# Will this change to a Trainium2 kernel pass its check?

The kernel runs 3 model parts in a row (whispd, granmoe, helium) on the 8 cores of one Trainium2 chip. It is written with Tile and Bass and kept as a source tree under src/, which a build step joins into one file. The check builds it, runs it in the instruction-level simulator with the race detector on, and compares the outputs with a reference. The source before the change passes.

## The change

~~~diff
--- a/src/common/prenorm.py
+++ b/src/common/prenorm.py
@@ -49,10 +49,9 @@
     for c in range(3, 6):
         src = k.pb[bank + 1][:, (c - 3) * rows : (c - 2) * rows]
         k.act.activation(out=out[:, c, :], in_=src, func=FN.Identity, scale=gain[:, c : c + 1], bias=bias[:, c : c + 1]).then_inc(k.sem(name + ".hi"), 1)
-def residual(k, name, tile, gain, bias, bank, out, meanwhile):
+def residual(k, name, tile, gain, bias, bank, out):
     statistics(k, name, [tile])
     normalize_banks(k, name, tile)
-    meanwhile()
     transposed(k, name, 1, gain, bias, bank, out, [[(name + ".dve", 5), (name + ".act", 3)]])
 ORDER = (0, 3, 1, 4, 2, 5)
 def ready(k, engine, name, c):
--- a/src/common/softmax.py
+++ b/src/common/softmax.py
@@ -1,4 +1,4 @@
-from src.common.kinds import FN, FREE, MAX, MUL
+from src.common.kinds import ADD, FN, FREE, MAX, MUL
 def negated_max(dve, out, scores):
     return dve.tensor_reduce(out=out, in_=scores, axis=FREE, op=MAX, negate=True)
 def max_row(pe, out, negated, ident):
@@ -6,10 +6,11 @@
     return pe.matmul(out, lhsT=negated, rhs=ident[0:rows, 0:rows], start=True, stop=True, skip_group_check=True)
 def weights(act, out, shifted, scale):
     return act.activation(out=out, in_=shifted, func=FN.Exp, scale=scale)
-def divide(dve, out, mixed, inverse, sem, at):
+def divide(dve, out, mixed, inverse, sem, at, bias):
     rows, heads, wide = mixed.shape
-    dve.reciprocal(out=inverse, in_=mixed[:, :, wide - 1]).then_inc(sem, 1)
+    e = wide - 1
+    dve.reciprocal(out=inverse, in_=mixed[:, :, e]).then_inc(sem, 1)
     dve.wait_ge(sem, at + 1)
-    by_head = inverse.rearrange("p (h o) -> p h o", o=1).broadcast_to([rows, heads, wide - 1])
-    return dve.tensor_tensor(out=out, in0=mixed[:, :, 0 : wide - 1], in1=by_head, op=MUL).then_inc(sem, 1)
+    for h in range(heads):
+        dve.scalar_tensor_tensor(out=out[:, h, :], in0=mixed[:, h, 0:e], scalar=inverse[:, h : h + 1], in1=bias[:, e * h : e * h + e], op0=MUL, op1=ADD).then_inc(sem, 1)
 
--- a/src/common/warm.py
+++ b/src/common/warm.py
@@ -1,7 +1,4 @@
 def spin(k, count, bank=7):
-    for _ in range(0):
+    for _ in range(count):
         k.pe.matmul(k.ps[bank][:, 0:128], lhsT=k.t.ident[:], rhs=k.t.ident[:], start=True, stop=True, skip_group_check=True)
-def spin_beside(k, count, bank, first):
-    for _ in range(0):
-        k.pe.matmul(k.ps[bank][0:96, first : first + 128], lhsT=k.t.ident[:, 0:96], rhs=k.t.ident[:], start=False, stop=True, skip_group_check=True)
 
--- a/src/schedule.py
+++ b/src/schedule.py
@@ -31,7 +31,6 @@
 def whispd(k, index):
     t = k.t
     k.pe.wait_ge(k.sem("consts.pool"), 1)
-    warm.spin(k, 40)
     wait(k, k.pe, ("vec.kv", 32), ("consts.dve", 2))
     norms.statistics(k, index)
     biases.emit(k, 0)
@@ -54,30 +53,27 @@
             cross_kv.piece(k, i // 4)
     qkv.emit(k, index)
     self_attn.scores(k)
-    warm.spin(k, 6)
     self_attn.maxima(k)
     self_attn.shift(k)
-    warm.spin(k, 8)
     self_attn.mix(k)
-    warm.spin(k, 8)
     self_attn.turned(k)
-    out_proj.gather(k, "heads", t.mix_t, t.mix_all, ("self.dve", 5))
+    out_proj.gather(k, "heads", t.mix_t, t.mix_all, ("self.dve", 7))
     out_proj.seed_x(k, index)
     norms.other_gains(k)
     cross_q.seed(k)
-    warm.spin(k, 24)
+    warm.spin(k, 14)
     out_proj.project(k, "heads", index, "wo", 2, t.mix_all)
-    norms.before_cross(k, meanwhile=lambda: warm.spin(k, 30))
+    norms.before_cross(k)
     cross_q.emit(k, index)
     out_proj.seed_bias(k)
     cross_attn.emit(k)
     cross_attn.finish(k)
     out_proj.gather(k, "heads2", t.mix_t2, t.mix_all2, ("cross.mix_t", 1))
     mlp.seed(k)
-    warm.spin(k, 30, bank=3)
+    warm.spin(k, 18, bank=3)
     consts.emit_folds(k)
     out_proj.project(k, "heads2", index, "wco", 6, t.mix_all2)
-    norms.before_mlp(k, meanwhile=lambda: warm.spin(k, 30, bank=3))
+    norms.before_mlp(k)
     tables.gelu(k)
     mlp.up(k, index)
     mlp.quarter(k)
@@ -91,7 +87,6 @@
     exchange.blank_elsewhere(k, k.t.y0_rest, k.t.y1, k.t.y2)
     for n in range(3):
         cache.keys(k, n, index)
-    warm.spin(k, 16, bank=4)
     granmoe_tokens.turned(k)
     granmoe_tokens.factor(k)
     tables.silu(k)
@@ -100,10 +95,10 @@
     combine.part(k)
 def helium(k, index):
     tables.logs(k)
-    warm.spin(k, 36, bank=3)
+    warm.spin(k, 26, bank=3)
     combine.scatter_helium(k)
     combine.gather_helium(k)
-    warm.spin(k, 36, bank=4)
+    warm.spin(k, 28, bank=4)
     helium_tokens.emit(k)
     combine.scattered(k)
     helium_qkv.project(k, index)
@@ -111,11 +106,10 @@
     attend.scores(k)
     attend.soft(k)
     combine.output(k)
-    warm.spin(k, 16, bank=4)
     attend.turned(k)
     attend.mix(k, index)
     output.residual(k)
-    warm.spin(k, 30, bank=7)
+    warm.spin(k, 12, bank=7)
     output.emit(k, index)
 def settle(k):
     exchange.landed(k, k.pool, "meet")
--- a/src/whispd/cross_attn.py
+++ b/src/whispd/cross_attn.py
@@ -1,5 +1,5 @@
 from concourse import mybir
-from src.common import exchange, softmax, warm
+from src.common import exchange, softmax
 from src.common.kinds import FREE
 from src.common.matmul import chain
 from src.common.order import wait
@@ -52,53 +52,40 @@
     if h == HEADS - 1:
         last.then_inc(k.sem("cross.pv"), 1)
 def emit(k):
-    idle = lambda n: warm.spin(k, n, bank=6)
-    beside = lambda n: warm.spin_beside(k, n, 6, 256)
-    wait(k, k.pe, ("kv.out", 18))
-    idle(10)
+    wait(k, k.pe, ("kv.keys", 12), ("kv.vals", 6))
     scores(k, 0)
     scores(k, 1)
-    idle(5)
     scores(k, 2)
-    idle(6)
     scores(k, 3)
-    idle(6)
     max_row(k, 0)
     row_copy(k, 0)
     scores(k, 4)
-    idle(5)
     shifted(k, 0, 0)
     scores(k, 5)
     shifted(k, 0, 1)
-    idle(5)
     shifted(k, 0, 2)
     scores(k, 6)
-    idle(5)
     max_row(k, 1)
     row_copy(k, 1)
     scores(k, 7)
-    idle(4)
     shifted(k, 1, 0)
     scores(k, 8)
     mix(k, 0)
     shifted(k, 1, 1)
-    beside(5)
     shifted(k, 1, 2)
     max_row(k, 2)
     row_copy(k, 2)
     mix(k, 1)
     shifted(k, 2, 0)
     shifted(k, 2, 1)
-    beside(6)
     shifted(k, 2, 2)
-    beside(5)
     mix(k, 2)
 def finish(k):
     t = k.t
     wait(k, k.dve, ("cross.pv", 1))
     mixed = k.ps[6][0:ROWS, 0 : HEADS * WIDE].rearrange("q (h e) -> q h e", h=HEADS)
-    softmax.divide(k.dve, t.mixed[:].rearrange("q (h e) -> q h e", h=HEADS), mixed, t.inverse[:], k.sem("cross.div"), 0)
-    wait(k, k.pe, ("cross.div", 2))
+    softmax.divide(k.dve, t.mixed[:].rearrange("q (h e) -> q h e", h=HEADS), mixed, t.inverse[:], k.sem("cross.div"), 0, t.v_bias[0:ROWS, 0, :])
+    wait(k, k.pe, ("cross.div", 4))
     turn(k.pe, [(k.pb[2][0:32, j * 96 : j * 96 + 96], t.mixed[:, j:192:6]) for j in range(6)], t.ident).then_inc(k.sem("cross.turned"), 1)
     wait(k, k.dve, ("cross.turned", 1))
     k.dve.tensor_copy(out=t.mix_t2[:], in_=k.pb[2][0:32, 0:576]).then_inc(k.sem("cross.mix_t"), 1)
--- a/src/whispd/cross_kv.py
+++ b/src/whispd/cross_kv.py
@@ -1,5 +1,4 @@
 from src.common import exchange
-from src.common.kinds import ADD
 from src.common.matmul import chain
 from src.common.order import wait
 from src.common.stream import need
@@ -16,7 +15,7 @@
     turn(k.pe, [(k.pb[7][:, c * 128 : c * 128 + 128], t.mem[:, i, c:768:6]) for c in range(6)], t.ident).then_inc(k.sem("kv.turned"), 1)
 def lifted(k, i):
     t = k.t
-    wait(k, k.act, ("kv.turned", i + 1), ("kv.pe", max(i - 1, 0)))
+    wait(k, k.act, ("kv.turned", i + 1), ("kv.pv", max(i - 1, 0)))
     k.act.copy(out=t.mem_t[:, i % 2], in_=k.pb[7][:, 0:768].rearrange("p (c r) -> p c r", c=6)).then_inc(k.sem("kv.mem_t"), 1)
 def products(k, i, index):
     t, ps, mem_t = k.t, k.ps[5 + i % 2], k.t.mem_t[:, i % 2]
@@ -24,19 +23,22 @@
         need(k, k.pe, index, "wck.0")
         need(k, k.pe, index, "wcv.0")
         wait(k, k.pe, ("bias.dve", 3))
-    wait(k, k.pe, ("kv.out", max(3 * i - 3, 0)), ("kv.mem_t", i + 1))
+    wait(k, k.pe, ("kv.keys", max(2 * i - 2, 0)), ("kv.mem_t", i + 1))
     for n, (out, cols) in enumerate(pair_and_third(ps, 128)):
-        chain(k.pe, out, [(t.wck[:, c, cols], mem_t[:, c, :]) for c in range(6)], opens=n == 0)
-    chain(k.pe, ps[:, 256:448], [(mem_t[:, c, :], t.wcv[:, c, :]) for c in range(6)]).then_inc(k.sem("kv.pe"), 1)
+        last = chain(k.pe, out, [(t.wck[:, c, cols], mem_t[:, c, :]) for c in range(6)], opens=n == 0)
+    last.then_inc(k.sem("kv.pk"), 1)
+    wait(k, k.pe, ("kv.vals", max(i - 1, 0)))
+    chain(k.pe, k.ps[i % 2][:, 0:192], [(mem_t[:, c, :], t.wcv[:, c, :]) for c in range(6)], opens=True).then_inc(k.sem("kv.pv"), 1)
 def copies(k, i):
-    t, ps, out = k.t, k.ps[5 + i % 2], k.sem("kv.out")
-    wait(k, k.dve, ("kv.pe", i + 1))
-    biases.keys_out(k, t.keys_c[0:E, i], ps, 0, 128, out)
-    by_head = lambda ap: ap.rearrange("r (h e) -> r h e", h=HEADS)
-    k.dve.tensor_tensor(out=t.values_c[:, i, :, 0:E], in0=by_head(ps[:, 256:448]), in1=by_head(t.v_bias[:, 0, :]), op=ADD).then_inc(out, 1)
+    t = k.t
+    wait(k, k.dve, ("kv.pk", i + 1))
+    biases.keys_out(k, t.keys_c[0:E, i], k.ps[5 + i % 2], 0, 128, k.sem("kv.keys"))
+    wait(k, k.act, ("kv.pv", i + 1))
+    by_head = k.ps[i % 2][:, 0:192].rearrange("r (h e) -> r h e", h=HEADS)
+    k.act.copy(out=t.values_c[:, i, :, 0:E], in_=by_head).then_inc(k.sem("kv.vals"), 1)
 def piece(k, n):
     t, (lo, hi) = k.t, PIECES[n]
-    wait(k, k.pool, ("kv.out", 3 * hi))
+    wait(k, k.pool, ("kv.keys", 2 * hi), ("kv.vals", hi))
     flat = lambda ap: ap.rearrange("p i h e -> p (i h e)")
     exchange.across_halves(k, f"kv.in{n}", [
         (flat(t.keys_c[0:E, OWN + lo : OWN + hi]), flat(t.keys_c[0:E, lo:hi])),
--- a/src/whispd/cross_q.py
+++ b/src/whispd/cross_q.py
@@ -5,7 +5,7 @@
 from src.whispd.config import B_CQ, E
 from src.whispd.qkv import pair_and_third
 def seed(k):
-    wait(k, k.pe, ("vec.cross", 64), ("self.dve", 5))
+    wait(k, k.pe, ("vec.cross", 64), ("self.dve", 7))
     for i, (out, cols) in enumerate(pair_and_third(k.ps[4], 96)):
         row(k.pe, out, k.t.rows[0:1, B_CQ + cols.start : B_CQ + cols.stop], k.t.ones[0:1, 0:96], opens=i == 0)
 def emit(k, index):
--- a/src/whispd/handover.py
+++ b/src/whispd/handover.py
@@ -17,7 +17,7 @@
     t = k.t
     wait(k, k.pool, ("mlp.part", 2))
     exchange.within_half(k, "slices", lambda g, member: (t.slices[OWN * g : OWN * g + OWN], t.part[OWN * member : OWN * member + OWN]))
-    warm.spin(k, 24, bank=4)
+    warm.spin(k, 14, bank=4)
     exchange.landed(k, k.pe, "slices", 32)
     wait(k, k.pe, ("consts.dve", 7))
     for bank, lo, hi in HALVES:
--- a/src/whispd/norms.py
+++ b/src/whispd/norms.py
@@ -25,8 +25,8 @@
     k.dve.tensor_copy(out=k.t.gains[:, 12:36], in_=k.t.gains_in[:, 12:36]).then_inc(k.sem("gains.dve"), 1)
     k.dve.wait_ge(k.sem("gains.dve"), 2)
     k.act.wait_ge(k.sem("gains.dve"), 2)
-def before_cross(k, meanwhile):
-    prenorm.residual(k, "ln_c", residual(k, "heads"), _of(k, c.GAIN_C), _of(k, c.BIAS_C), 2, k.t.h_t[:, :, 0:96], meanwhile)
-def before_mlp(k, meanwhile):
-    prenorm.residual(k, "ln_m", residual(k, "heads2"), _of(k, c.GAIN_M), _of(k, c.BIAS_M), 2, k.t.h_t[:, :, 0:96], meanwhile)
+def before_cross(k):
+    prenorm.residual(k, "ln_c", residual(k, "heads"), _of(k, c.GAIN_C), _of(k, c.BIAS_C), 2, k.t.h_t[:, :, 0:96])
+def before_mlp(k):
+    prenorm.residual(k, "ln_m", residual(k, "heads2"), _of(k, c.GAIN_M), _of(k, c.BIAS_M), 2, k.t.h_t[:, :, 0:96])
 
--- a/src/whispd/qkv.py
+++ b/src/whispd/qkv.py
@@ -1,4 +1,4 @@
-from src.common.kinds import ADD, ds
+from src.common.kinds import ds
 from src.common.matmul import chain, row
 from src.common.order import wait
 from src.common.stream import need
@@ -34,8 +34,6 @@
     k.act.copy(out=t.queries[0:E, 1, :], in_=ps[4][E : 2 * E, mine]).then_inc(act, 1)
     wait(k, k.dve, ("qkv.pe", 2), ("bias.dve", 6))
     biases.keys_out(k, t.keys[0:E], ps[2], 1, 192, dve)
-    k.dve.wait_ge(k.sem("qkv.pe"), 3)
-    by_head = lambda ap, j: ap.rearrange("r (j h e) -> r j h e", j=j, h=3)
-    wide = by_head(t.v_bias[0:ROWS, 1, :], 1).broadcast_to([ROWS, 2, 3, E])
-    k.dve.tensor_tensor(out=t.values[:, :, :, 0:E], in0=by_head(ps[3][0:ROWS, 0:384], 2), in1=wide, op=ADD).then_inc(dve, 1)
+    k.act.wait_ge(k.sem("qkv.pe"), 3)
+    k.act.copy(out=t.values[:, :, :, 0:E], in_=ps[3][0:ROWS, 0:384].rearrange("r (j h e) -> r j h e", j=2, h=3)).then_inc(act, 1)
 
--- a/src/whispd/self_attn.py
+++ b/src/whispd/self_attn.py
@@ -23,7 +23,7 @@
     softmax.negated_max(k.dve, t.neg[:, 0:2], ps[4][0:ROWS, 0:384].rearrange("q (h r) -> q h r", h=2)).then_inc(dve, 1)
     k.dve.wait_ge(done, 2)
     softmax.negated_max(k.dve, t.neg[:, 2:3], ps[2][0:ROWS, 0:192]).then_inc(dve, 1)
-    wait(k, pe, ("qkv.dve", 3), ("self.dve", 2))
+    wait(k, pe, ("qkv.act", 3), ("self.dve", 2))
     for h in range(HEADS):
         last = softmax.max_row(pe, ps[3][E : E + 1, h * 96 : h * 96 + 96], t.neg[:, h : h + 1], t.ident)
     last.then_inc(done, 1)
@@ -54,10 +54,10 @@
     last.then_inc(done, 1)
     k.dve.wait_ge(done, 6)
     mixed = ps[3][0:ROWS, 0 : HEADS * WIDE].rearrange("q (h e) -> q h e", h=HEADS)
-    softmax.divide(k.dve, t.mixed[:].rearrange("q (h e) -> q h e", h=HEADS), mixed, t.inverse[:], k.sem("self.dve"), 2)
+    softmax.divide(k.dve, t.mixed[:].rearrange("q (h e) -> q h e", h=HEADS), mixed, t.inverse[:], k.sem("self.dve"), 2, t.v_bias[0:ROWS, 1, :])
 def turned(k):
     t, done = k.t, k.sem("self.pe")
-    wait(k, k.pe, ("self.dve", 4))
+    wait(k, k.pe, ("self.dve", 6))
     turn(k.pe, [(k.pb[4][0:32, j * 96 : j * 96 + 96], t.mixed[:, j:192:6]) for j in range(6)], t.ident).then_inc(done, 1)
     k.dve.wait_ge(done, 7)
     k.dve.tensor_copy(out=t.mix_t[:], in_=k.pb[4][0:32, 0:576]).then_inc(k.sem("self.dve"), 1)
~~~

## Review

The diff moves the value bias from the keys/values copies into softmax.divide, renames semaphores and puts cross values in banks 0 and 1. Which order do the whispd steps have in schedule.py, and where do the kv copies stand?

~~~text
$ cat -n src/schedule.py | sed -n '1,80p'
1	from src.common import consts, exchange, stream, tables, vectors, warm
2	from src.common.order import wait
3	from src.granmoe import combine, experts
4	from src.granmoe import loads as granmoe_loads
5	from src.granmoe import tokens as granmoe_tokens
6	from src.helium import attend, cache, output
7	from src.helium import loads as helium_loads
8	from src.helium import qkv as helium_qkv
9	from src.helium import tokens as helium_tokens
10	from src.whispd import biases, cross_attn, cross_kv, cross_q, handover, loads, mlp, norms, out_proj, qkv, self_attn
11	def emit(k):
12	    early, late = granmoe_loads.weights(k)
13	    every = loads.weights(k) + early + helium_loads.cached_keys(k) + late + helium_loads.weights(k)
14	    index = {load.name: i for i, load in enumerate(every)}
15	    enter(k, every)
16	    whispd(k, index)
17	    granmoe(k, index)
18	    helium(k, index)
19	    settle(k)
20	def enter(k, every):
21	    vectors.fetch(k, k.sp, "kv", loads.group(k, "kv"))
22	    stream.issue(k, every)
23	    tables.logs(k)
24	    k.locate()
25	    consts.emit(k)
26	    exchange.meet(k)
27	    for name in ("gain", "qkv", "cross", "mlp"):
28	        vectors.fetch(k, k.pool, name, loads.group(k, name))
29	    vectors.fetch(k, k.pool, "granmoe", granmoe_loads.vectors(k))
30	    vectors.fetch(k, k.pool, "helium", helium_loads.vectors(k))
31	def whispd(k, index):
32	    t = k.t
33	    k.pe.wait_ge(k.sem("consts.pool"), 1)
34	    warm.spin(k, 40)
35	    wait(k, k.pe, ("vec.kv", 32), ("consts.dve", 2))
36	    norms.statistics(k, index)
37	    biases.emit(k, 0)
38	    norms.normalize(k)
39	    cross_kv.turned(k, 0, index)
40	    cross_kv.lifted(k, 0)
41	    for i in range(cross_kv.OWN):
42	        if i + 1 < cross_kv.OWN:
43	            cross_kv.turned(k, i + 1, index)
44	            cross_kv.lifted(k, i + 1)
45	        cross_kv.products(k, i, index)
46	        cross_kv.copies(k, i)
47	        if i == 2:
48	            norms.turn_in(k)
49	        if i == 4:
50	            wait(k, k.pe, ("vec.qkv", 48), ("ln_a.hi", 3))
51	            qkv.seed(k)
52	            biases.emit(k, 1)
53	        if i in (3, 5):
54	            cross_kv.piece(k, i // 4)
55	    qkv.emit(k, index)
56	    self_attn.scores(k)
57	    warm.spin(k, 6)
58	    self_attn.maxima(k)
59	    self_attn.shift(k)
60	    warm.spin(k, 8)
61	    self_attn.mix(k)
62	    warm.spin(k, 8)
63	    self_attn.turned(k)
64	    out_proj.gather(k, "heads", t.mix_t, t.mix_all, ("self.dve", 5))
65	    out_proj.seed_x(k, index)
66	    norms.other_gains(k)
67	    cross_q.seed(k)
68	    warm.spin(k, 24)
69	    out_proj.project(k, "heads", index, "wo", 2, t.mix_all)
70	    norms.before_cross(k, meanwhile=lambda: warm.spin(k, 30))
71	    cross_q.emit(k, index)
72	    out_proj.seed_bias(k)
73	    cross_attn.emit(k)
74	    cross_attn.finish(k)
75	    out_proj.gather(k, "heads2", t.mix_t2, t.mix_all2, ("cross.mix_t", 1))
76	    mlp.seed(k)
77	    warm.spin(k, 30, bank=3)
78	    consts.emit_folds(k)
79	    out_proj.project(k, "heads2", index, "wco", 6, t.mix_all2)
80	    norms.before_mlp(k, meanwhile=lambda: warm.spin(k, 30, bank=3))
~~~

The diff replaces the old kv.pe and kv.out counts in cross_kv.py. What order and what banks do the loads, turns, lifts, products and copies of the cross keys and values have?

~~~text
$ cat -n src/whispd/cross_kv.py | sed -n '1,60p'
1	from src.common import exchange
2	from src.common.kinds import ADD
3	from src.common.matmul import chain
4	from src.common.order import wait
5	from src.common.stream import need
6	from src.common.transpose import turn
7	from src.whispd import biases
8	from src.whispd.config import E, HEADS
9	from src.whispd.qkv import pair_and_third
10	OWN = 6
11	PIECES = ((0, 4), (4, 6))
12	def turned(k, i, index):
13	    t = k.t
14	    need(k, k.pe, index, f"mem.{(0, 1, 1, 3, 3, 3)[i]}")
15	    wait(k, k.pe, ("kv.mem_t", i))
16	    turn(k.pe, [(k.pb[7][:, c * 128 : c * 128 + 128], t.mem[:, i, c:768:6]) for c in range(6)], t.ident).then_inc(k.sem("kv.turned"), 1)
17	def lifted(k, i):
18	    t = k.t
19	    wait(k, k.act, ("kv.turned", i + 1), ("kv.pe", max(i - 1, 0)))
20	    k.act.copy(out=t.mem_t[:, i % 2], in_=k.pb[7][:, 0:768].rearrange("p (c r) -> p c r", c=6)).then_inc(k.sem("kv.mem_t"), 1)
21	def products(k, i, index):
22	    t, ps, mem_t = k.t, k.ps[5 + i % 2], k.t.mem_t[:, i % 2]
23	    if i == 0:
24	        need(k, k.pe, index, "wck.0")
25	        need(k, k.pe, index, "wcv.0")
26	        wait(k, k.pe, ("bias.dve", 3))
27	    wait(k, k.pe, ("kv.out", max(3 * i - 3, 0)), ("kv.mem_t", i + 1))
28	    for n, (out, cols) in enumerate(pair_and_third(ps, 128)):
29	        chain(k.pe, out, [(t.wck[:, c, cols], mem_t[:, c, :]) for c in range(6)], opens=n == 0)
30	    chain(k.pe, ps[:, 256:448], [(mem_t[:, c, :], t.wcv[:, c, :]) for c in range(6)]).then_inc(k.sem("kv.pe"), 1)
31	def copies(k, i):
32	    t, ps, out = k.t, k.ps[5 + i % 2], k.sem("kv.out")
33	    wait(k, k.dve, ("kv.pe", i + 1))
34	    biases.keys_out(k, t.keys_c[0:E, i], ps, 0, 128, out)
35	    by_head = lambda ap: ap.rearrange("r (h e) -> r h e", h=HEADS)
36	    k.dve.tensor_tensor(out=t.values_c[:, i, :, 0:E], in0=by_head(ps[:, 256:448]), in1=by_head(t.v_bias[:, 0, :]), op=ADD).then_inc(out, 1)
37	def piece(k, n):
38	    t, (lo, hi) = k.t, PIECES[n]
39	    wait(k, k.pool, ("kv.out", 3 * hi))
40	    flat = lambda ap: ap.rearrange("p i h e -> p (i h e)")
41	    exchange.across_halves(k, f"kv.in{n}", [
42	        (flat(t.keys_c[0:E, OWN + lo : OWN + hi]), flat(t.keys_c[0:E, lo:hi])),
43	        (flat(t.values_c[:, OWN + lo : OWN + hi]), flat(t.values_c[:, lo:hi])),
44	    ])
~~~

The diff turns the self-attention wait on qkv.dve 3 into one on qkv.act 3 and renumbers the waits for self.dve. Which engine order and which counts does self-attention rely on?

~~~text
$ cat -n src/whispd/self_attn.py | sed -n '1,65p'
1	from src.common import softmax
2	from src.common.kinds import ds
3	from src.common.matmul import chain
4	from src.common.order import wait
5	from src.common.transpose import turn
6	from src.whispd.config import E, HEADS, ROWS, SCALE, WIDE
7	SHIFTED = (4, 2)
8	def scores(k):
9	    t, ps, pe = k.t, k.ps, k.pe
10	    ident = t.ident[0:ROWS, 0:ROWS]
11	    wait(k, pe, ("consts.pool", 5), ("qkv.act", 2), ("qkv.dve", 2))
12	    for bank, heads in ((4, (0, 1)), (2, (2,))):
13	        n = len(heads)
14	        wide = t.mask[:, ds(k.at.pe_mask, 192)].rearrange("q (o r) -> q o r", o=1).broadcast_to([ROWS, n, 192])
15	        chain(pe, ps[bank][0:ROWS, 0 : n * 192].rearrange("q (h r) -> q h r", h=n), [(ident, wide)], opens=True)
16	        for i, h in enumerate(heads):
17	            last = chain(pe, ps[bank][0:ROWS, i * 192 : i * 192 + 192], [(t.queries[0:E, h, :], t.keys[0:E, h, :])])
18	        last.then_inc(k.sem("self.pe"), 1)
19	def maxima(k):
20	    t, ps, pe = k.t, k.ps, k.pe
21	    done, dve = k.sem("self.pe"), k.sem("self.dve")
22	    k.dve.wait_ge(done, 1)
23	    softmax.negated_max(k.dve, t.neg[:, 0:2], ps[4][0:ROWS, 0:384].rearrange("q (h r) -> q h r", h=2)).then_inc(dve, 1)
24	    k.dve.wait_ge(done, 2)
25	    softmax.negated_max(k.dve, t.neg[:, 2:3], ps[2][0:ROWS, 0:192]).then_inc(dve, 1)
26	    wait(k, pe, ("qkv.dve", 3), ("self.dve", 2))
27	    for h in range(HEADS):
28	        last = softmax.max_row(pe, ps[3][E : E + 1, h * 96 : h * 96 + 96], t.neg[:, h : h + 1], t.ident)
29	    last.then_inc(done, 1)
30	    k.act.wait_ge(done, 3)
31	    k.act.copy(out=t.queries[E : E + 1], in_=ps[3][E : E + 1, 0:288].rearrange("e (h q) -> e h q", h=3)).then_inc(k.sem("self.act"), 1)
32	def shift(k):
33	    t, ps, pe = k.t, k.ps, k.pe
34	    done = k.sem("self.pe")
35	    strip = t.mask_t[:].rearrange("r j q -> r (j q)")
36	    for j, bank in enumerate(SHIFTED):
37	        hidden = strip[:, ds(k.at.pe_mask + 96 * j, 96)].rearrange("r (o q) -> r o q", o=1).broadcast_to([ROWS, HEADS, 96])
38	        chain(pe, ps[bank][0:ROWS, 0:288].rearrange("r (h q) -> r h q", h=3), [(t.ident[0:ROWS, 0:ROWS], hidden)], opens=True)
39	    wait(k, pe, ("self.act", 1))
40	    for j, bank in enumerate(SHIFTED):
41	        for h in range(HEADS):
42	            last = chain(pe, ps[bank][0:ROWS, h * 96 : h * 96 + 96], [(t.keys[:, h, j * 96 : j * 96 + 96], t.queries[:, h, :])])
43	        last.then_inc(done, 1)
44	        k.act.wait_ge(done, 4 + j)
45	        softmax.weights(k.act, t.probs[:, j, :], ps[bank][0:ROWS, 0:288], SCALE).then_inc(k.sem("self.act"), 1)
46	def mix(k):
47	    t, ps, pe = k.t, k.ps, k.pe
48	    done = k.sem("self.pe")
49	    wait(k, pe, ("consts.dve", 3))
50	    for j in range(2):
51	        wait(k, pe, ("self.act", 2 + j))
52	        for h in range(HEADS):
53	            last = chain(pe, ps[3][0:ROWS, h * WIDE : h * WIDE + WIDE], [(t.probs[:, j, h * 96 : h * 96 + 96], t.values[:, j, h, :])], opens=j == 0 and h == 0)
54	    last.then_inc(done, 1)
55	    k.dve.wait_ge(done, 6)
56	    mixed = ps[3][0:ROWS, 0 : HEADS * WIDE].rearrange("q (h e) -> q h e", h=HEADS)
57	    softmax.divide(k.dve, t.mixed[:].rearrange("q (h e) -> q h e", h=HEADS), mixed, t.inverse[:], k.sem("self.dve"), 2)
58	def turned(k):
59	    t, done = k.t, k.sem("self.pe")
60	    wait(k, k.pe, ("self.dve", 4))
61	    turn(k.pe, [(k.pb[4][0:32, j * 96 : j * 96 + 96], t.mixed[:, j:192:6]) for j in range(6)], t.ident).then_inc(done, 1)
62	    k.dve.wait_ge(done, 7)
63	    k.dve.tensor_copy(out=t.mix_t[:], in_=k.pb[4][0:32, 0:576]).then_inc(k.sem("self.dve"), 1)
~~~

The diff moves the self values copy in qkv.py from one engine to another. Which queries, keys and values copies increment qkv.act and qkv.dve, and in which order?

~~~text
$ cat -n src/whispd/qkv.py | sed -n '1,60p'
1	from src.common.kinds import ADD, ds
2	from src.common.matmul import chain, row
3	from src.common.order import wait
4	from src.common.stream import need
5	from src.whispd import biases
6	from src.whispd.config import B_Q, E, ROWS
7	def pair_and_third(bank, n):
8	    return ((bank[:, 0:n], slice(0, 2 * E)), (bank[0:E, n : 2 * n], slice(2 * E, 3 * E)))
9	def seed(k):
10	    wait(k, k.pe, ("vec.qkv", 48), ("consts.dve", 2))
11	    for i, (out, cols) in enumerate(pair_and_third(k.ps[4], 192)):
12	        row(k.pe, out, k.t.rows[0:1, B_Q + cols.start : B_Q + cols.stop], k.t.ones[0:1, 0:192], opens=i == 0)
13	def emit(k, index):
14	    t, ps, pe = k.t, k.ps, k.pe
15	    done = k.sem("qkv.pe")
16	    wait(k, pe, ("ln_a.lo", 3), ("ln_a.hi", 3))
17	    for bank, name in ((4, "wq"), (2, "wk")):
18	        need(k, pe, index, name + ".0")
19	        for i, (out, cols) in enumerate(pair_and_third(ps[bank], 192)):
20	            last = chain(pe, out, [(getattr(t, name)[:, c, cols], t.h_t[:, c, :]) for c in range(6)], opens=bank == 2 and i == 0)
21	        last.then_inc(done, 1)
22	    need(k, pe, index, "wv.0")
23	    wait(k, pe, ("bias.dve", 6))
24	    for j in range(2):
25	        last = chain(pe, ps[3][0:ROWS, j * 192 : j * 192 + 192], [(t.h_t[:, c, j * 96 : j * 96 + 96], t.wv[:, c, :]) for c in range(6)], opens=j == 0)
26	    last.then_inc(done, 1)
27	    copies(k)
28	def copies(k):
29	    t, ps, act, dve = k.t, k.ps, k.sem("qkv.act"), k.sem("qkv.dve")
30	    k.act.wait_ge(k.sem("qkv.pe"), 1)
31	    mine = ds(k.at.act_rows, 96)
32	    both = ps[4][0:E, 0:384].rearrange("e (h q) -> e h q", h=2)
33	    k.act.copy(out=t.queries[0:E, 0:3:2, :], in_=both[:, :, mine]).then_inc(act, 1)
34	    k.act.copy(out=t.queries[0:E, 1, :], in_=ps[4][E : 2 * E, mine]).then_inc(act, 1)
35	    wait(k, k.dve, ("qkv.pe", 2), ("bias.dve", 6))
36	    biases.keys_out(k, t.keys[0:E], ps[2], 1, 192, dve)
37	    k.dve.wait_ge(k.sem("qkv.pe"), 3)
38	    by_head = lambda ap, j: ap.rearrange("r (j h e) -> r j h e", j=j, h=3)
39	    wide = by_head(t.v_bias[0:ROWS, 1, :], 1).broadcast_to([ROWS, 2, 3, E])
40	    k.dve.tensor_tensor(out=t.values[:, :, :, 0:E], in0=by_head(ps[3][0:ROWS, 0:384], 2), in1=wide, op=ADD).then_inc(dve, 1)
~~~

The diff also replaces the cross-attention wait on kv.out. Which banks does cross attention use, and what orders its scores and its mixes after the values?

~~~text
$ cat -n src/whispd/cross_attn.py | sed -n '1,80p'
1	from concourse import mybir
2	from src.common import exchange, softmax, warm
3	from src.common.kinds import FREE
4	from src.common.matmul import chain
5	from src.common.order import wait
6	from src.common.transpose import turn
7	from src.whispd.config import E, HEADS, ROWS, SCALE, TILES, WIDE
8	ROUNDS = 3
9	RING = 2
10	SHIFTED = (5, 7)
11	def scores(k, r):
12	    t, (h, j) = k.t, divmod(r, ROUNDS)
13	    bank = k.ps[2 + r % RING]
14	    if r == 0:
15	        wait(k, k.pe, ("cq.act", 2))
16	    if r in (1, 2):
17	        exchange.landed(k, k.pe, f"kv.in{r - 1}", 16)
18	    if r >= RING:
19	        before, step = divmod(r - RING, ROUNDS)
20	        wait(k, k.pe, ("cross.max", 4 * before + step + 1))
21	    chain(k.pe, bank[0:ROWS, :].rearrange("q (i r) -> q i r", i=4), [(t.queries_c[0:E, h, :], t.keys_c[0:E, 4 * j : 4 * j + 4, h, :])], opens=True).then_inc(k.sem("cross.s"), 1)
22	    k.dve.wait_ge(k.sem("cross.s"), r + 1)
23	    softmax.negated_max(k.dve, t.neg9[:, r : r + 1], bank[0:ROWS, :]).then_inc(k.sem("cross.max"), 1)
24	    if j == ROUNDS - 1:
25	        k.dve.wait_ge(k.sem("cross.max"), 4 * h + 3)
26	        k.dve.tensor_reduce(out=t.neg[:, h : h + 1], in_=t.neg9[:, 3 * h : 3 * h + 3], axis=FREE, op=mybir.AluOpType.min).then_inc(k.sem("cross.max"), 1)
27	def max_row(k, h):
28	    t = k.t
29	    wait(k, k.pe, ("cross.max", 4 * h + 4), ("cross.row", h))
30	    src = k.ps[4][E : E + 1, h * 96 : h * 96 + 96]
31	    softmax.max_row(k.pe, src, t.neg[:, h : h + 1], t.ident).then_inc(k.sem("cross.r"), 1)
32	def row_copy(k, h):
33	    k.act.wait_ge(k.sem("cross.r"), h + 1)
34	    k.act.copy(out=k.t.queries_c[E : E + 1, h, :], in_=k.ps[4][E : E + 1, h * 96 : h * 96 + 96]).then_inc(k.sem("cross.row"), 1)
35	def shifted(k, h, j):
36	    t, u = k.t, ROUNDS * h + j
37	    bank = k.ps[SHIFTED[u % 2]]
38	    wait(k, k.pe, ("cross.exp", u - 1) if u >= 2 else ("kv.mem_t", 6))
39	    wait(k, k.pe, ("cross.row", h + 1))
40	    for i in range(4):
41	        last = k.pe.matmul(bank[:, i * 96 : i * 96 + 96], lhsT=t.keys_c[:, 4 * j + i, h, :], rhs=t.queries_c[:, h, :], start=i == 0, stop=True, skip_group_check=True)
42	    last.then_inc(k.sem("cross.st"), 1)
43	    k.act.wait_ge(k.sem("cross.st"), u + 1)
44	    out = t.probs_c[:, h, 4 * j : 4 * j + 4, :]
45	    softmax.weights(k.act, out, bank[:, 0:384].rearrange("r (i q) -> r i q", i=4), SCALE).then_inc(k.sem("cross.exp"), 1)
46	def mix(k, h):
47	    t = k.t
48	    for i in range(TILES):
49	        if i % 4 == 0:
50	            wait(k, k.pe, ("cross.exp", ROUNDS * h + i // 4 + 1))
51	        last = chain(k.pe, k.ps[6][0:ROWS, h * WIDE : h * WIDE + WIDE], [(t.probs_c[:, h, i, :], t.values_c[:, i, h, :])], opens=h == 0 and i == 0)
52	    if h == HEADS - 1:
53	        last.then_inc(k.sem("cross.pv"), 1)
54	def emit(k):
55	    idle = lambda n: warm.spin(k, n, bank=6)
56	    beside = lambda n: warm.spin_beside(k, n, 6, 256)
57	    wait(k, k.pe, ("kv.out", 18))
58	    idle(10)
59	    scores(k, 0)
60	    scores(k, 1)
61	    idle(5)
62	    scores(k, 2)
63	    idle(6)
64	    scores(k, 3)
65	    idle(6)
66	    max_row(k, 0)
67	    row_copy(k, 0)
68	    scores(k, 4)
69	    idle(5)
70	    shifted(k, 0, 0)
71	    scores(k, 5)
72	    shifted(k, 0, 1)
73	    idle(5)
74	    shifted(k, 0, 2)
75	    scores(k, 6)
76	    idle(5)
77	    max_row(k, 1)
78	    row_copy(k, 1)
79	    scores(k, 7)
80	    idle(4)
~~~

Hazards: banks 0 and 1 of the new values chains, v_bias read much later, semaphore counts, ACT order, and spins that were empty loops and now write banks. Values bias now has to survive until cross_attn finishes. The question is where v_bias is allocated, placed, written and read in src.

~~~text
$ grep -rnE 'v_bias|inverse|warm\.|spin|kv\.out|kv\.pe' src
src/schedule.py:34:    warm.spin(k, 40)
src/schedule.py:57:    warm.spin(k, 6)
src/schedule.py:60:    warm.spin(k, 8)
src/schedule.py:62:    warm.spin(k, 8)
src/schedule.py:68:    warm.spin(k, 24)
src/schedule.py:70:    norms.before_cross(k, meanwhile=lambda: warm.spin(k, 30))
src/schedule.py:77:    warm.spin(k, 30, bank=3)
src/schedule.py:80:    norms.before_mlp(k, meanwhile=lambda: warm.spin(k, 30, bank=3))
src/schedule.py:94:    warm.spin(k, 16, bank=4)
src/schedule.py:103:    warm.spin(k, 36, bank=3)
src/schedule.py:106:    warm.spin(k, 36, bank=4)
src/schedule.py:114:    warm.spin(k, 16, bank=4)
src/schedule.py:118:    warm.spin(k, 30, bank=7)
src/common/warm.py:1:def spin(k, count, bank=7):
src/common/warm.py:4:def spin_beside(k, count, bank, first):
src/common/softmax.py:9:def divide(dve, out, mixed, inverse, sem, at):
src/common/softmax.py:11:    dve.reciprocal(out=inverse, in_=mixed[:, :, wide - 1]).then_inc(sem, 1)
src/common/softmax.py:13:    by_head = inverse.rearrange("p (h o) -> p h o", o=1).broadcast_to([rows, heads, wide - 1])
src/whispd/cross_attn.py:55:    idle = lambda n: warm.spin(k, n, bank=6)
src/whispd/cross_attn.py:56:    beside = lambda n: warm.spin_beside(k, n, 6, 256)
src/whispd/cross_attn.py:57:    wait(k, k.pe, ("kv.out", 18))
src/whispd/cross_attn.py:100:    softmax.divide(k.dve, t.mixed[:].rearrange("q (h e) -> q h e", h=HEADS), mixed, t.inverse[:], k.sem("cross.div"), 0)
src/whispd/cross_kv.py:19:    wait(k, k.act, ("kv.turned", i + 1), ("kv.pe", max(i - 1, 0)))
src/whispd/cross_kv.py:27:    wait(k, k.pe, ("kv.out", max(3 * i - 3, 0)), ("kv.mem_t", i + 1))
src/whispd/cross_kv.py:30:    chain(k.pe, ps[:, 256:448], [(mem_t[:, c, :], t.wcv[:, c, :]) for c in range(6)]).then_inc(k.sem("kv.pe"), 1)
src/whispd/cross_kv.py:32:    t, ps, out = k.t, k.ps[5 + i % 2], k.sem("kv.out")
src/whispd/cross_kv.py:33:    wait(k, k.dve, ("kv.pe", i + 1))
src/whispd/cross_kv.py:36:    k.dve.tensor_tensor(out=t.values_c[:, i, :, 0:E], in0=by_head(ps[:, 256:448]), in1=by_head(t.v_bias[:, 0, :]), op=ADD).then_inc(out, 1)
src/whispd/cross_kv.py:39:    wait(k, k.pool, ("kv.out", 3 * hi))
src/whispd/handover.py:20:    warm.spin(k, 24, bank=4)
src/whispd/biases.py:15:    k.dve.tensor_copy(out=t.v_bias[:, n, :], in_=bank[:, 0:192]).then_inc(k.sem("bias.dve"), 1)
src/whispd/plan.py:22:    ("v_bias", [128, 2, 192], BF16),
src/whispd/plan.py:34:    ("inverse", [96, 3], F32),
src/whispd/self_attn.py:57:    softmax.divide(k.dve, t.mixed[:].rearrange("q (h e) -> q h e", h=HEADS), mixed, t.inverse[:], k.sem("self.dve"), 2)
src/whispd/qkv.py:15:    done = k.sem("qkv.pe")
src/whispd/qkv.py:30:    k.act.wait_ge(k.sem("qkv.pe"), 1)
src/whispd/qkv.py:35:    wait(k, k.dve, ("qkv.pe", 2), ("bias.dve", 6))
src/whispd/qkv.py:37:    k.dve.wait_ge(k.sem("qkv.pe"), 3)
src/whispd/qkv.py:39:    wide = by_head(t.v_bias[0:ROWS, 1, :], 1).broadcast_to([ROWS, 2, 3, E])
~~~

cross_kv.py and qkv.py wait for bias.dve. Which bank does biases.emit write, which engine writes v_bias, and how many increments does keys_out make?

~~~text
$ cat -n src/whispd/biases.py | sed -n '1,60p'
1	from src.common.kinds import ADD
2	from src.common.matmul import row
3	from src.common.order import wait
4	from src.whispd.config import B_CK, B_CV, B_K, B_V, E
5	def emit(k, n):
6	    t, bank, ones = k.t, k.ps[(5, 3)[n]], k.t.ones
7	    first_k, first_v = ((B_CK, B_CV), (B_K, B_V))[n]
8	    for h in range(3):
9	        at = E if h == 1 else 0
10	        row(k.pe, bank[at : at + E, 192 + h : 193 + h], t.rows[0:1, first_k + h * E : first_k + h * E + E], ones[0:1, 0:1], opens=h < 2)
11	    row(k.pe, bank[:, 0:192], ones[0:1, 0:128], t.rows[0:1, first_v : first_v + 192], opens=True).then_inc(k.sem("bias.pe"), 1)
12	    wait(k, k.dve, ("bias.pe", n + 1))
13	    k.dve.tensor_copy(out=t.k_bias[0:E, n, 0:3:2], in_=bank[0:E, 192:195:2]).then_inc(k.sem("bias.dve"), 1)
14	    k.dve.tensor_copy(out=t.k_bias[E : 2 * E, n, 1:2], in_=bank[E : 2 * E, 193:194]).then_inc(k.sem("bias.dve"), 1)
15	    k.dve.tensor_copy(out=t.v_bias[:, n, :], in_=bank[:, 0:192]).then_inc(k.sem("bias.dve"), 1)
16	def keys_out(k, out, bank, n, width, sem):
17	    t, dve = k.t, k.dve
18	    both = bank[0:E, 0 : 2 * width].rearrange("e (h r) -> e h r", h=2)
19	    wide = t.k_bias[0:E, n, 0:3:2].rearrange("e (h o) -> e h o", o=1).broadcast_to([E, 2, width])
20	    dve.tensor_tensor(out=out[:, 0:3:2, :], in0=both, in1=wide, op=ADD).then_inc(sem, 1)
21	    dve.tensor_scalar(out=out[:, 1, :], in0=bank[E : 2 * E, 0:width], scalar1=t.k_bias[E : 2 * E, n, 1:2], scalar2=None, op0=ADD).then_inc(sem, 1)
~~~

v_bias is [128, 2, 192] in BF16 and inverse is F32 in plan.py; keys_out makes two increments. Where does plan.py place v_bias, and which tiles lie on the same bytes?

~~~text
$ cat -n src/whispd/plan.py | sed -n '1,75p'
1	from src.common import plan as shared
2	from src.common.arena import lay
3	from src.common.kinds import BF16, F32
4	STREAM, _ = lay("stream", 0, [
5	    ("wq", [128, 6, 192], BF16),
6	    ("wk", [128, 6, 192], BF16),
7	    ("wv", [128, 6, 192], BF16),
8	    ("mem", [128, 6, 768], BF16),
9	    ("wck", [128, 6, 192], BF16),
10	    ("wcv", [128, 6, 192], BF16),
11	    ("wo", [128, 6, 768], BF16),
12	    ("wcq", [128, 6, 192], BF16),
13	    ("wco", [128, 6, 768], BF16),
14	    ("wup", [128, 6, 768], BF16),
15	    ("wdown", [128, 6, 768], BF16),
16	])
17	CONSTS, CONSTS_END = lay("consts", shared.END, [
18	    ("rows", [1, 4224], BF16),
19	    ("gains_in", [128, 36], BF16),
20	    ("gains", [128, 36], F32),
21	    ("k_bias", [128, 2, 3], F32),
22	    ("v_bias", [128, 2, 192], BF16),
23	])
24	STATE, STATE_END = lay("state", 0, [
25	    ("x", [96, 2, 768], BF16),
26	    ("xn", [96, 2, 768], BF16),
27	    ("h_t", [128, 6, 192], BF16),
28	    ("ln_stats", [96, 2, 2, 6], F32),
29	    ("ln_mean", [96, 2, 2], F32),
30	    ("ln_rstd", [96, 2], F32),
31	    ("ln_shift", [96, 1], F32),
32	    ("neg", [96, 3], BF16),
33	    ("neg9", [96, 9], F32),
34	    ("inverse", [96, 3], F32),
35	    ("queries", [65, 3, 96], BF16),
36	    ("keys", [65, 3, 192], BF16),
37	    ("values", [96, 2, 3, 65], BF16),
38	    ("probs", [96, 2, 288], BF16),
39	    ("mixed", [96, 192], BF16),
40	    ("mix_t", [32, 576], BF16),
41	    ("mix_all", [128, 6, 96], BF16),
42	    ("queries_c", [65, 3, 96], BF16),
43	    ("keys_c", [65, 12, 3, 128], BF16),
44	    ("values_c", [128, 12, 3, 65], BF16),
45	    ("mem_t", [128, 2, 6, 128], BF16),
46	    ("mix_t2", [32, 576], BF16),
47	    ("mix_all2", [128, 6, 96], BF16),
48	    ("slices", [96, 768], BF16),
49	    ("y0", [128, 768], BF16),
50	])
51	AT = {name: at for name, _, _, _, at in STATE}
52	OVER_X, _ = lay("state", AT["x"], [("probs_c", [128, 3, 12, 96], BF16)])
53	OVER_PROBS, _ = lay("state", AT["x"], [("quarter_x", [96, 768], F32)])
54	OVER_KEYS, _ = lay("state", AT["keys_c"], [
55	    ("hid_t", [128, 6, 96], BF16),
56	    ("part", [96, 768], BF16),
57	])
58	OWN, OVER_END = lay("state", AT["keys_c"] + 7680, [("own", [24, 768], BF16)])
59	AT |= {name: at for name, _, _, _, at in OVER_KEYS}
60	assert OVER_END <= AT["values_c"]
61	OVER_MEM, _ = lay("state", AT["mem_t"] + 1536, [("y0_rest", [64, 768], BF16)])
62	PLACES = STREAM + CONSTS + STATE + OWN + OVER_MEM + OVER_X + OVER_PROBS + OVER_KEYS
~~~

The spins become real matmuls before the projections. Which banks does out_proj seed and project, and what do seed_x, seed_bias and residual touch?

~~~text
$ cat -n src/whispd/out_proj.py | sed -n '1,60p'
1	from src.common import exchange
2	from src.common.kinds import ds
3	from src.common.matmul import chain, row
4	from src.common.order import wait
5	from src.common.stream import need
6	from src.whispd.config import B_CO, B_O, ROWS
7	HALVES = ((0, 0, 512), (1, 512, 768))
8	def seed_x(k, index):
9	    need(k, k.pe, index, "x")
10	    wait(k, k.pe, ("vec.cross", 64))
11	    x = k.t.x[:].rearrange("q p d -> q (p d)")
12	    for bank, lo, hi in HALVES:
13	        out = k.ps[bank][0:ROWS, 0 : hi - lo]
14	        chain(k.pe, out, [(k.t.ident[0:ROWS, 0:ROWS], x[:, ds(k.at.pe_half + lo, hi - lo)])], opens=True)
15	        row(k.pe, out, k.t.ones[0:1, 0:96], k.t.rows[0:1, B_O + lo : B_O + hi])
16	def seed_bias(k):
17	    wait(k, k.pe, ("vec.mlp", 80), ("ln_c.dve", 5), ("ln_c.act", 3))
18	    for bank, lo, hi in HALVES:
19	        row(k.pe, k.ps[bank][0:ROWS, 0 : hi - lo], k.t.ones[0:1, 0:96], k.t.rows[0:1, B_CO + lo : B_CO + hi])
20	def gather(k, name, src, out, after):
21	    wait(k, k.pool, after)
22	    exchange.within_half(k, name, lambda g, member: (out[32 * g : 32 * g + 32].rearrange("p j q -> p (j q)"), src[:]))
23	def project(k, name, index, weights, pieces, mixed):
24	    w = getattr(k.t, weights)
25	    for i in range(max(pieces - 3, 0), pieces):
26	        need(k, k.pe, index, f"{weights}.{i}")
27	    exchange.landed(k, k.pe, name, 32)
28	    for bank, lo, hi in HALVES:
29	        chain(k.pe, k.ps[bank][0:ROWS, 0 : hi - lo], [(mixed[:, j, :], w[:, j, lo:hi]) for j in range(6)]).then_inc(k.sem(name + ".pe"), 1)
30	def residual(k, name):
31	    return [(k.ps[bank][0:ROWS, 0 : hi - lo], lo, [(name + ".pe", bank + 1)]) for bank, lo, hi in HALVES]
~~~

Spins of bank 3 stand after mlp.seed and of bank 4 in handover.py. Which banks does mlp.py seed and read, and what does it wait for?

~~~text
$ cat -n src/whispd/mlp.py | sed -n '1,52p'
1	from src.common import exchange
2	from src.common.kinds import ADD, FN
3	from src.common.matmul import chain, row
4	from src.common.order import wait
5	from src.common.prenorm import ORDER, ready
6	from src.common.stream import need
7	from src.whispd.config import B_DOWN, B_UP, ROWS
8	from src.whispd.out_proj import HALVES
9	def seed(k):
10	    t = k.t
11	    for m in range(6):
12	        row(k.pe, _hidden(k, m), t.rows[0:1, B_UP + 128 * m : B_UP + 128 * m + 128], t.ones[0:1, 0:96], opens=m % 3 == 0)
13	    for bank, lo, hi in HALVES:
14	        row(k.pe, k.ps[6 + bank][0:ROWS, 0 : hi - lo], t.quarter[0:1, 0:96], t.rows[0:1, B_DOWN + lo : B_DOWN + hi], opens=True)
15	def _hidden(k, m):
16	    return k.ps[4 + m // 3][:, m % 3 * 96 : m % 3 * 96 + 96]
17	def up(k, index):
18	    t = k.t
19	    for i in (3, 4, 5):
20	        need(k, k.pe, index, f"wup.{i}")
21	    for m in range(6):
22	        for c in ORDER:
23	            if m == 0:
24	                ready(k, k.pe, "ln_m", c)
25	            last = chain(k.pe, _hidden(k, m), [(t.wup[:, c, 128 * m : 128 * m + 128], t.h_t[:, c, 0:96])])
26	        if m % 3 == 2:
27	            last.then_inc(k.sem("mlp.up"), 1)
28	    exchange.left(k, k.act, ("kv.in0", 16), ("kv.in1", 16))
29	    for i in range(2):
30	        wait(k, k.act, ("mlp.up", i + 1))
31	        k.act.activation(out=t.hid_t[:, 3 * i : 3 * i + 3, :], in_=k.ps[4 + i][:, 0:288].rearrange("f (m q) -> f m q", m=3), func=FN.Gelu_apprx_tanh).then_inc(k.sem("mlp.act"), 1)
32	def quarter(k):
33	    wait(k, k.act, ("ln_m.dve", 5), ("ln_m.act", 3))
34	    for bank, lo, hi in HALVES:
35	        k.act.mul(k.t.quarter_x[:, lo:hi], k.ps[bank][0:ROWS, 0 : hi - lo], 0.25).then_inc(k.sem("mlp.quarter"), 1)
36	def down(k, index):
37	    t = k.t
38	    for i in range(2):
39	        need(k, k.pe, index, f"wdown.{i}")
40	    for bank, lo, hi in HALVES:
41	        for m in range(6):
42	            wait(k, k.pe, ("mlp.act", m // 3 + 1))
43	            last = chain(k.pe, k.ps[6 + bank][0:ROWS, 0 : hi - lo], [(t.hid_t[:, m, :], t.wdown[:, m, lo:hi])])
44	        last.then_inc(k.sem("mlp.down"), 1)
45	    for bank, lo, hi in HALVES:
46	        wait(k, k.dve, ("mlp.down", bank + 1), ("mlp.quarter", bank + 1))
47	        k.dve.tensor_tensor(out=t.part[:, lo:hi], in0=k.ps[6 + bank][0:ROWS, 0 : hi - lo], in1=t.quarter_x[:, lo:hi], op=ADD).then_inc(k.sem("mlp.part"), 1)
~~~

seed_x writes banks 0 and 1 with no wait for kv.vals 5 or 6; only in-order ACT progress could cover the last values copies. Still open: who writes the ones columns of values and values_c. The 0:E columns were written by DVE and are now written by ACT, so if consts.py memsets whole tiles, those memsets have to be ordered before the ACT copies. What do consts.emit and emit_folds write?

~~~text
$ cat -n src/common/consts.py | sed -n '1,70p'
1	from src.common.kinds import ADD, FREE, GE, NE
2	from src.common.order import wait
3	HIDDEN = -float(2**100)
4	def emit(k):
5	    t, pool, dve = k.t, k.pool, k.dve
6	    p, d = k.sem("consts.pool"), k.sem("consts.dve")
7	    dve.memset(t.ident[:], 0.0)
8	    dve.memset(t.mask[:, 0:192], 0.0)
9	    dve.memset(t.mask[:, 192:288], HIDDEN)
10	    dve.memset(t.mask_t[:, 0:2, :], 0.0)
11	    dve.memset(t.mask_t[:, 2, :], HIDDEN).then_inc(d, 1)
12	    dve.memset(t.ones_col[:], 1.0)
13	    dve.memset(t.quarter[:], 0.25)
14	    dve.memset(t.ones[:], 1.0).then_inc(d, 1)
15	    dve.memset(t.values[:, :, :, 64], 1.0)
16	    dve.memset(t.values_c[:, 0:6, :, 64], 1.0).then_inc(d, 1)
17	    wait(k, pool, ("consts.dve", 1))
18	    for step, (out, op, sign, n) in enumerate(((t.ident[:], NE, 1, 128), (t.mask[:, 96:192], GE, 1, 96), (t.mask_t[:, 1, :], GE, -1, 96))):
19	        wait(k, pool, ("consts.pool", step))
20	        fill = 1.0 if op == NE else HIDDEN
21	        pool.affine_select(out=out, in_=out, compare_op=op, fill=fill, base=0, pattern=[[-sign, n]], channel_multiplier=sign).then_inc(p, 1)
22	    for step, out in enumerate((t.keys[64:65], t.keys_c[64:65]), 3):
23	        wait(k, pool, ("consts.pool", step))
24	        pool.memset(out, 1.0).then_inc(p, 1)
25	def emit_folds(k):
26	    t, dve, d = k.t, k.dve, k.sem("consts.dve")
27	    with k.nc.allow_low_precision(reason="sums of one 1 and zeros"):
28	        for out, rows, n in ((t.fold24, 96, 24), (t.fold16, 128, 16), (t.fold3, 24, 3)):
29	            copies = t.ident[0:rows, 0:rows].rearrange("r (c i) -> r i c", i=n)
30	            dve.tensor_reduce(out=out[:], in_=copies, axis=FREE, op=ADD).then_inc(d, 1)
31	        dve.tensor_tensor(out=t.batch[:], in0=t.ident[0:64, 0:24], in1=t.ident[0:64, 32:56], op=ADD).then_inc(d, 1)
~~~

consts.py memsets column 64 with DVE, before bias.dve 3, so ACT's 0:64 writes are ordered and disjoint. v_bias lies in the consts part behind shared.END and must now live until cross_attn.finish. Which other plans lay tiles, and at which offsets?

~~~text
$ grep -rnE 'lay\(|AT\[|END|assert' src
src/common/arena.py:5:FIRST, END = 16512, 229344
src/common/arena.py:11:assert FIRST + _at <= END, FIRST + _at
src/common/arena.py:12:def lay(region, start, rows):
src/common/arena.py:18:    assert at <= REGIONS[region][1], (region, start, at)
src/common/arena.py:33:        nc.sbuf_tensor("slab", [128, END - FIRST], mybir.dt.uint8),
src/common/routes.py:10:    assert engines & peer.peer_dma_mask == engines, (int(arm), to, hex(engines))
src/common/plan.py:3:PLACES, END = lay("consts", 0, [
src/whispd/plan.py:4:STREAM, _ = lay("stream", 0, [
src/whispd/plan.py:17:CONSTS, CONSTS_END = lay("consts", shared.END, [
src/whispd/plan.py:24:STATE, STATE_END = lay("state", 0, [
src/whispd/plan.py:52:OVER_X, _ = lay("state", AT["x"], [("probs_c", [128, 3, 12, 96], BF16)])
src/whispd/plan.py:53:OVER_PROBS, _ = lay("state", AT["x"], [("quarter_x", [96, 768], F32)])
src/whispd/plan.py:54:OVER_KEYS, _ = lay("state", AT["keys_c"], [
src/whispd/plan.py:58:OWN, OVER_END = lay("state", AT["keys_c"] + 7680, [("own", [24, 768], BF16)])
src/whispd/plan.py:60:assert OVER_END <= AT["values_c"]
src/whispd/plan.py:61:OVER_MEM, _ = lay("state", AT["mem_t"] + 1536, [("y0_rest", [64, 768], BF16)])
src/granmoe/plan.py:4:EXPERTS, _ = lay("experts", 0, [(f"{n}{e}", [128, 4, 1024] if n == "wd" else [128, 8, 512], BF16) for e in range(4) for n in ("wg", "wu", "wd")])
src/granmoe/plan.py:5:CONSTS, CONSTS_END = lay("consts", before.CONSTS_END, [
src/granmoe/plan.py:14:LOW, LOW_END = lay("state", 0, [
src/granmoe/plan.py:21:assert LOW_END <= before.AT["keys_c"]
src/granmoe/plan.py:22:HIGH, HIGH_END = lay("state", before.AT["keys_c"], [
src/granmoe/plan.py:27:assert HIGH_END <= before.AT["keys_c"] + 7680
src/granmoe/plan.py:28:FAR, FAR_END = lay("state", before.AT["values_c"], [
src/granmoe/plan.py:33:assert FAR_END <= before.AT["mem_t"] + 1536
src/build.py:87:            assert isinstance(n.ctx, ast.Load) and n.lineno == n.end_lineno, f"{at}: not supported"
src/helium/plan.py:5:STREAM, _ = lay("stream", 0, [
src/helium/plan.py:23:CONSTS, _ = lay("consts", before.CONSTS_END, [
src/helium/plan.py:32:LOW, LOW_END = lay("state", before.LOW_END, [
src/helium/plan.py:45:assert LOW_END <= whispd.AT["keys_c"]
~~~

The two later consts lists begin at before.CONSTS_END, past v_bias. The whispd hazards seem closed on the lines read, except whether in-order ACT progress satisfies the detector, for which consts.py lines 7 to 11, on DVE, are the nearest precedent; the helium code around its spins was not read. The question is what the check of the changed kernel gives.

## Verdict

1. The change moves the value bias behind the softmax division, copies values with ACT, puts cross values in banks 0 and 1 and makes spins real matmuls. Normalised weights sum to one, so adding v_bias afterwards is equal; index 0 is cross, index 1 self (biases.py line 7).
2. v_bias lives longer: granmoe and helium consts begin at CONSTS_END, behind it. DVE waits for bias.dve 6 (qkv.py line 35).
3. Counts: keys_out makes two increments, hence 12 and 6. Division adds four: self.dve 6, then mix_t 7; cross.div 4.
4. ACT order: lifted(i+1) precedes copies(i), and the PE waits for kv.vals i-1, so no cycle appears.
5. Ones columns: the DVE memset (consts.py lines 15, 16) precedes bias.dve 3, which products waits for.
6. Spins in whispd: bank 7 follows kv.mem_t 6; bank 3 follows cross.max 12; bank 4 follows mlp.act 2.
7. Weightiest: seed_x reopens banks 0 and 1 without waiting for kv.vals 6. The PE has waited for self.act 3 in mix, an ACT increment behind those copies. consts.py lines 7 to 11 already let one later increment cover earlier instructions.

Forecast: passes.

## The check

~~~text
tile_stack_whispd_granmoe_helium.py: 45 modules, 1488 lines
Relative error of output 0 in the simulator: 4.685e-03
Relative error of output 1 in the simulator: 5.065e-03
Relative error of output 2 in the simulator: 6.042e-03
1 passed
~~~

## What the pass rests on

The check passed with relative errors of at most 6.042e-03, but does not show why. In self_attn.py the PE's max_row overwrites bank 3, which ACT now reads for the values. Which conditions stand ahead of max_row in the changed file?

~~~text
$ cat -n src/whispd/self_attn.py | sed -n '19,46p'
19	def maxima(k):
20	    t, ps, pe = k.t, k.ps, k.pe
21	    done, dve = k.sem("self.pe"), k.sem("self.dve")
22	    k.dve.wait_ge(done, 1)
23	    softmax.negated_max(k.dve, t.neg[:, 0:2], ps[4][0:ROWS, 0:384].rearrange("q (h r) -> q h r", h=2)).then_inc(dve, 1)
24	    k.dve.wait_ge(done, 2)
25	    softmax.negated_max(k.dve, t.neg[:, 2:3], ps[2][0:ROWS, 0:192]).then_inc(dve, 1)
26	    wait(k, pe, ("qkv.act", 3), ("self.dve", 2))
27	    for h in range(HEADS):
28	        last = softmax.max_row(pe, ps[3][E : E + 1, h * 96 : h * 96 + 96], t.neg[:, h : h + 1], t.ident)
29	    last.then_inc(done, 1)
30	    k.act.wait_ge(done, 3)
31	    k.act.copy(out=t.queries[E : E + 1], in_=ps[3][E : E + 1, 0:288].rearrange("e (h q) -> e h q", h=3)).then_inc(k.sem("self.act"), 1)
32	def shift(k):
33	    t, ps, pe = k.t, k.ps, k.pe
34	    done = k.sem("self.pe")
35	    strip = t.mask_t[:].rearrange("r j q -> r (j q)")
36	    for j, bank in enumerate(SHIFTED):
37	        hidden = strip[:, ds(k.at.pe_mask + 96 * j, 96)].rearrange("r (o q) -> r o q", o=1).broadcast_to([ROWS, HEADS, 96])
38	        chain(pe, ps[bank][0:ROWS, 0:288].rearrange("r (h q) -> r h q", h=3), [(t.ident[0:ROWS, 0:ROWS], hidden)], opens=True)
39	    wait(k, pe, ("self.act", 1))
40	    for j, bank in enumerate(SHIFTED):
41	        for h in range(HEADS):
42	            last = chain(pe, ps[bank][0:ROWS, h * 96 : h * 96 + 96], [(t.keys[:, h, j * 96 : j * 96 + 96], t.queries[:, h, :])])
43	        last.then_inc(done, 1)
44	        k.act.wait_ge(done, 4 + j)
45	        softmax.weights(k.act, t.probs[:, j, :], ps[bank][0:ROWS, 0:288], SCALE).then_inc(k.sem("self.act"), 1)
46	def mix(k):
~~~

The other side of that access is the values copy on ACT. Which increments does qkv.act get in the changed qkv.py, and does the copy read row 64 of bank 3?

~~~text
$ cat -n src/whispd/qkv.py | sed -n '22,40p'
22	    need(k, pe, index, "wv.0")
23	    wait(k, pe, ("bias.dve", 6))
24	    for j in range(2):
25	        last = chain(pe, ps[3][0:ROWS, j * 192 : j * 192 + 192], [(t.h_t[:, c, j * 96 : j * 96 + 96], t.wv[:, c, :]) for c in range(6)], opens=j == 0)
26	    last.then_inc(done, 1)
27	    copies(k)
28	def copies(k):
29	    t, ps, act, dve = k.t, k.ps, k.sem("qkv.act"), k.sem("qkv.dve")
30	    k.act.wait_ge(k.sem("qkv.pe"), 1)
31	    mine = ds(k.at.act_rows, 96)
32	    both = ps[4][0:E, 0:384].rearrange("e (h q) -> e h q", h=2)
33	    k.act.copy(out=t.queries[0:E, 0:3:2, :], in_=both[:, :, mine]).then_inc(act, 1)
34	    k.act.copy(out=t.queries[0:E, 1, :], in_=ps[4][E : 2 * E, mine]).then_inc(act, 1)
35	    wait(k, k.dve, ("qkv.pe", 2), ("bias.dve", 6))
36	    biases.keys_out(k, t.keys[0:E], ps[2], 1, 192, dve)
37	    k.act.wait_ge(k.sem("qkv.pe"), 3)
38	    k.act.copy(out=t.values[:, :, :, 0:E], in_=ps[3][0:ROWS, 0:384].rearrange("r (j h e) -> r j h e", j=2, h=3)).then_inc(act, 1)
~~~

The lines show that qkv.act 3 and self.dve 2 stand ahead of max_row, that qkv.act 3 comes from the values copy, and that this copy reads rows 0:ROWS of bank 3. Does the race detector report the PE writing row E of bank 3 when the wait for qkv.act 3 is gone?

In self_attn.py line 26 the wait for qkv.act 3 keeps the PE's max_row, which writes row E, columns 0:288 of bank 3, behind the ACT values copy of qkv.py line 38, which reads rows 0:ROWS, columns 0:384 of that bank. Without it the PE waits there for self.dve 2, reached by two DVE maxima that do not follow that copy. The earlier qkv.act 2 is reached before it too. The later waits for self.act protect values, but come after the overwrite, so the race detector should report it.

~~~diff
--- a/src/whispd/self_attn.py
+++ b/src/whispd/self_attn.py
@@ -23,7 +23,7 @@
     softmax.negated_max(k.dve, t.neg[:, 0:2], ps[4][0:ROWS, 0:384].rearrange("q (h r) -> q h r", h=2)).then_inc(dve, 1)
     k.dve.wait_ge(done, 2)
     softmax.negated_max(k.dve, t.neg[:, 2:3], ps[2][0:ROWS, 0:192]).then_inc(dve, 1)
-    wait(k, pe, ("qkv.act", 3), ("self.dve", 2))
+    wait(k, pe, ("self.dve", 2))
     for h in range(HEADS):
         last = softmax.max_row(pe, ps[3][E : E + 1, h * 96 : h * 96 + 96], t.neg[:, h : h + 1], t.ident)
     last.then_inc(done, 1)
~~~

PSUM bank conflict: the simulator's race detector should stop the run with a PsumBankConflict on PSUM bank 3, likely between the ACT values copy of qkv.py line 38 and the PE matmul of max_row in self_attn.py line 28.

~~~text
tile_stack_whispd_granmoe_helium.py: 45 modules, 1488 lines
E   concourse.bass_interp.WorkerRaceCondition: Worker process crashed during simulation: 1 (exit code 1), 2 (exit code 1), 3 (exit code 1), 4 (exit code 1), 5 (exit code 1), 6 (exit code 1), 7 (exit code 1), 8 (exit code 1)
E   Worker 1 raised bass_rust.PsumBankConflict: PSUM bank conflict (core 0): PE WRITE(banks) and the earlier Activation READ(banks) both use PSUM bank 3, partitions 64-95, and nothing orders them: the earlier instruction is Activation instruction #22 and engine PE is only synchronized with Activation instructions through #21. Two engines may not access one 2048-byte PSUM bank within the same 32-partition quadrant at the same time, reads included and whether or not their bytes overlap (here partitions 0-95 on Activation and 64-64 on PE): the bank is one single-ported RAM per partition and the hardware does not arbitrate. On trn2 the NEFF runs to completion and NRT reports TRAINIUM_NC_ERROR_TYPE_PSUM_COLLISION (NRT_EXEC_COMPLETED_WITH_ERR, code 1004), a colliding read can return corrupted data and a colliding Activation or DVE write is mostly dropped; measured for every pairing of a PE write, an Activation read or write and a DVE read or write in one block, clean across quadrants and across banks. Order the two with a semaphore wait, or put them on different banks. (neuron-cc's schedul
E   Prior Instruction I-3858 : ACT TensorCopy wait:S[qkv.pe]>=3 out=[dt.bfloat16@timed_kernel/values_132_set:[[390, 96], [65, 6], [1, 64]]] in=[dt.float32@banks_set+1536:[[4096, 96], [1, 384]]]  update:S[qkv.act]++1 layer=timed_kernel
E   Current Instruction I-3872 :  PE Matmult wait:S[self.dve]>=2 out=[dt.float32@banks_set+263680:[[4096, 1], [1, 96]]] in=[dt.bfloat16@timed_kernel/ident_94_set:[[128, 96], [1, 96]], dt.bfloat16@timed_kernel/neg_127_set:[[3, 96], [1, 1]]] start_tensor_calc=True stop_tensor_calc=True tile_size=(128, 32) tile_position=(0, 64)  layer=timed_kernel
E   Prior READ AP: PhysicalAccessPattern(ap=[[4096, 96], [1, 384]], offset=1536, dtype=dt.float32, dynamic_ap_info=None, memref='banks', memsetref='banks_set', shape_register=None, bass_ap=None)
E   Current WRITE AP: PhysicalAccessPattern(ap=[[4096, 1], [1, 96]], offset=263680, dtype=dt.float32, dynamic_ap_info=None, memref='banks', memsetref='banks_set', shape_register=None, bass_ap=None)
E   Prior Instruction Traceback:
E     File "test_sim_stack_whispd_granmoe_helium.py", line 1161, in test_tile_stack_whispd_granmoe_helium
E       _rtest()
E     File "test_sim_stack_whispd_granmoe_helium.py", line 867, in test_tile_stack_whispd_granmoe_helium
E       _ret = tile_stack_whispd_granmoe_helium_kernel(tc, ins, outs)
E     File "src/main.py:19, in tile_stack_whispd_granmoe_helium_kernel
E       schedule__emit(k)
E     File "src/schedule.py:16, in schedule__emit
E       schedule__whispd(k, index)
E     File "src/schedule.py:54, in schedule__whispd
E       whispd_qkv__emit(k, index)
E     File "src/whispd/qkv.py:27, in whispd_qkv__emit
E       whispd_qkv__copies(k)
E     File "src/whispd/qkv.py:38, in whispd_qkv__copies
E       k.act.copy(out=t.values[:, :, :, 0:whispd_config__E], in_=ps[3][0:whispd_config__ROWS, 0:384].rearrange("r (j h e) -> r j h e", j=2, h=3)).then_inc(act, 1)
E   Current Instruction Traceback:
E     File "test_sim_stack_whispd_granmoe_helium.py", line 1161, in test_tile_stack_whispd_granmoe_helium
E       _rtest()
E     File "test_sim_stack_whispd_granmoe_helium.py", line 867, in test_tile_stack_whispd_granmoe_helium
E       _ret = tile_stack_whispd_granmoe_helium_kernel(tc, ins, outs)
E     File "src/main.py:19, in tile_stack_whispd_granmoe_helium_kernel
E       schedule__emit(k)
E     File "src/schedule.py:16, in schedule__emit
E       schedule__whispd(k, index)
E     File "src/schedule.py:56, in schedule__whispd
E       whispd_self_attn__maxima(k)
E     File "src/whispd/self_attn.py:28, in whispd_self_attn__maxima
E       last = common_softmax__max_row(pe, ps[3][whispd_config__E : whispd_config__E + 1, h * 96 : h * 96 + 96], t.neg[:, h : h + 1], t.ident)
E     File "src/common/softmax.py:6, in common_softmax__max_row
E       return pe.matmul(out, lhsT=negated, rhs=ident[0:rows, 0:rows], start=True, stop=True, skip_group_check=True)
E   (The other workers' errors are in this exception's `raised`, and on stderr.)
1 failed
~~~

## Why

In self_attn.py the PE's max_row writes row E of PSUM bank 3, which the ACT values copy in qkv.py line 38 reads. The change moved that copy from DVE to ACT, and the PE's wait moved with it, from qkv.dve 3 to qkv.act 3. With that wait the check passed; without it, worker 1 raised PsumBankConflict on bank 3 between these two instructions: the PE was synchronized with ACT through #21, and the copy is #22. The runs do not isolate the renumbered counts, the later bias addition, banks 0 and 1, or the spins.

Before and after the change, the PE's overwrite of bank 3 waited for the increment made by the values copy, on whichever engine it ran; with self.dve 2 alone left at that wait, the run failed.

Read before the verdict: src/schedule.py:1-80, src/whispd/cross_kv.py:1-60, src/whispd/self_attn.py:1-65, src/whispd/qkv.py:1-60, src/whispd/cross_attn.py:1-80, src/whispd/biases.py:1-60, src/whispd/plan.py:1-75, src/whispd/out_proj.py:1-60, src/whispd/mlp.py:1-52, src/common/consts.py:1-70.
